# Will this change to a Trainium2 kernel pass its check?

The kernel runs 3 model parts in a row (internlm, longf, tinymoe) on the 8 cores of one Trainium2 chip. It is written with Tile and Bass and kept as a source tree under src/, which a build step joins into one file. The check builds it, runs it in the instruction-level simulator with the race detector on, and compares the outputs with a reference. The source before the change passes.

## The change

~~~diff
--- a/src/common/order.py
+++ b/src/common/order.py
@@ -6,4 +6,7 @@
         engine.nop().then_inc(self.sems[n], 1)
     def hold(self, queue, n):
         queue.wait_ge(self.sems[n], 1)
+    def hold_sends(self, n):
+        with self.tc.tile_critical(name=f"hold_{n}", done={}):
+            self.hold(self.tc.nc.gpsimd, n)
 
--- a/src/common/softmax.py
+++ b/src/common/softmax.py
@@ -1,16 +1,15 @@
 from src.common.types import ALU, FN, FREE
 def exponents(nc, weights, scores, scale, small):
-    low, bias, total = (small[:, n, :] for n in range(3))
     for n, score in enumerate(scores):
-        nc.vector.reduce_max(low[:, n : n + 1], score, axis=FREE, negate=True)
-    nc.vector.tensor_single_scalar(bias, low, scale, ALU.mult)
-    for n, score in enumerate(scores):
-        one = slice(n, n + 1)
-        nc.scalar.activation(weights[n], score, FN.Exp, bias=bias[:, one], scale=scale, accum_out=total[:, one])
+        low, bias, total = (small[:, m, n : n + 1] for m in range(3))
+        nc.vector.reduce_max(low, score, axis=FREE, negate=True)
+        nc.vector.tensor_single_scalar(bias, low, scale, ALU.mult)
+        nc.scalar.activation(weights[n], score, FN.Exp, bias=bias, scale=scale, accum_out=total)
 def normalize(nc, weights, small):
-    nc.vector.reciprocal(small[:, 3, :], small[:, 2, :])
     for n, tile in enumerate(weights):
-        nc.vector.tensor_scalar_mul(tile, tile, small[:, 3, n : n + 1])
+        total, inverse = (small[:, m, n : n + 1] for m in (2, 3))
+        nc.vector.reciprocal(inverse, total)
+        nc.vector.tensor_scalar_mul(tile, tile, inverse)
 def softmax(nc, weights, scores, scale, small):
     exponents(nc, weights, scores, scale, small)
     normalize(nc, weights, small)
--- a/src/schedule.py
+++ b/src/schedule.py
@@ -102,7 +102,9 @@
             lambda: own.finish(k, self.link, p),
         )
         return {
+            "mark": lambda n: k.marks.pass_by(k.nc.tensor, n),
             "mark_sent": lambda n: k.marks.pass_by(k.nc.gpsimd, n),
+            "hold_sends": lambda n: k.marks.hold_sends(n),
             "late_consts": lambda: k.consts.late(),
             "warm": lambda n: keep_warm(k.nc, k.flips.take("warm", [P, 512], F32)[:], p.w_o[:, 0, 0:512], 2 * n),
             "near_consts": lambda: near.constants(k, p),
--- a/src/score.py
+++ b/src/score.py
@@ -38,7 +38,9 @@
 own_lift = step("own_lift")
 own_lower = step("own_lower")
 spread_norm = step("spread_norm")
+mark = step("mark")
 mark_sent = step("mark_sent")
+hold_sends = step("hold_sends")
 warm = step("warm")
 load_heads = step("load_heads")
 load_biases = step("load_biases")
@@ -66,23 +68,23 @@
     flip_weights(3), turn(4), mix(3), flip_heads(4), begin_weights(4), near_out(1), near_out(2), end_weights(4), near_out(3),
 )
 CROSSING = (
-    mark_sent(1), load_lift(0, 1, after=1), load_lower(0, after=1), links(0), near_consts(),
-    flip2(0), project2(0), flip2(1), flip_heads2(0), project2(1), flip2(2),
-    store_near(1, 2, 3), flip_heads2(1), project2(2), flip_weights(4), flip_heads2(2),
+    links(0), near_consts(), flip2(0), project2(0), flip2(1), flip_heads2(0), project2(1), flip2(2), mark(1),
+    load_lift(0, 1, after=1), store_near(1, 2, 3), flip_heads2(1), project2(2), flip_weights(4), flip_heads2(2),
 )
 LONGF = (
-    near_attend(0), mix(4), near_attend(1), near(0), near_attend(2), near_attend(3), mark_sent(2), load_lift(1, after=2),
-    flip_rows(), weigh2(0), far_out(1), far_out(2), near_out(4),
+    near_attend(0), mix(4), near_attend(1), near(0), warm(2), near_attend(2), near_attend(3),
+    flip_rows(), weigh2(0), mark(2), load_lift(1, after=2), load_lower(0, after=2), far_out(1), far_out(2), near_out(4),
     near(1), far_out(3), near(2), near_out(0), near(3), near(4), near(5), near(6),
     flip2(3), project2(3), load_small(),
     near(7), mark_sent(3), load_lower(1, after=3), load_lift(2), flip_heads2(3), far_out(4), far_out(0), load_own(),
     near(8), store_near(4), links(1),
 )
 TINYMOE = (
-    flip3(), flip_weights2(0), weigh2(1), mix2(0), lift(0, 0), scales(), flip_weights2(1), weigh2(2), lift(0, 1), mix2(1),
-    factors(), flip_weights2(2), weigh2(3), lift(0, 2), mix2(2), lift(0, 3), flip_weights2(3), mix2(3), own(0), gate(0),
-    load_lower(2), load_lift(3), lift(1), gate(1), load_lift(4), spread_norm(0), spread_norm(1), send_far(),
-    lower(0), load_lower(3), own(1), lift(2), own(2), gate(2), lower(1), load_lower(4), store_far(), expert(3), expert(4),
+    flip3(), flip_weights2(0), weigh2(1), mix2(0), lift(0, 0), lift(0, 1), scales(), flip_weights2(1), weigh2(2), lift(0, 2),
+    mix2(1), lift(0, 3), load_lift(3), factors(), flip_weights2(2), weigh2(3), lift(1, 0), mix2(2), lift(1, 1),
+    flip_weights2(3), mix2(3), own(0), load_lower(2), gate(0), lift(1, 2), lift(1, 3), load_lift(4), gate(1),
+    spread_norm(0), spread_norm(1), lower(0), load_lower(3), own(1), lift(2), own(2), gate(2), lower(1), load_lower(4),
+    expert(3), expert(4), mark(4), hold_sends(4), send_far(), store_far(),
     own_lift(0), own_lift(1), own_lift(2), own_lower(0), own_lower(1), own_lower(2), own_lower(3), own_lower(4),
     own_lower(5), own(3), lower(4), finish(0), own(4), finish(1), finish(2),
 )
~~~

## Review

The change moves marks, loads and sends in src/score.py and adds hold_sends in src/common/order.py. What do the steps in src/schedule.py call, and how are links and loads created there?

~~~text
$ cat -n src/schedule.py | sed -n '1,80p'
1	from contextlib import ExitStack
2	from src import score
3	from src.common.exchange import exchange
4	from src.common.pe import keep_warm
5	from src.common.program import Program
6	from src.common.types import F32, P
7	from src.internlm import attention as attention1
8	from src.internlm import loads as loads1
9	from src.internlm import output as output1
10	from src.internlm import qkv as qkv1
11	from src.internlm import tokens as tokens1
12	from src.internlm.config import STEPS as STEPS1
13	from src.internlm.config import TILES as TILES1
14	from src.internlm.plan import Plan as Plan1
15	from src.longf import attention as attention2
16	from src.longf import loads as loads2
17	from src.longf import near, own
18	from src.longf import params as params2
19	from src.longf import qkv as qkv2
20	from src.longf import tokens as tokens2
21	from src.longf.plan import Plan as Plan2
22	from src.tinymoe import experts as experts3
23	from src.tinymoe import loads as loads3
24	from src.tinymoe import output as output3
25	from src.tinymoe import tokens as tokens3
26	from src.tinymoe.pipeline import Pipeline
27	from src.tinymoe.plan import Plan as Plan3
28	QUARTER = STEPS1 // 4
29	LATER_SENDS = 12
30	class Schedule:
31	    def __init__(self, k):
32	        self.k, self.core, self.pool_core = k, k.nc.sync.partition_id(), k.nc.gpsimd.partition_id()
33	        self.one, self.two, self.three = Plan1(k), Plan2(k), Plan3(k)
34	        self.links = ExitStack()
35	        self.link = self.mark = None
36	        self.steps = self.internlm() | self.longf() | self.tinymoe()
37	    def connect(self, outs, sends, stream=None, spare=0):
38	        self.links.close()
39	        self.link = self.links.enter_context(exchange(self.k.tc, outs, sends, stream, spare))
40	    def play(self, steps):
41	        for step in steps:
42	            self.mark = step.after
43	            self.steps[step.name](*step.numbers)
44	    def load(self, loads):
45	        self.k.stream.load(loads, self.mark)
46	    def begin(self):
47	        self.load(loads1.first_loads(self.k, self.one))
48	        self.connect([t[:] for t in self.one.mix_all[:-1] + [self.one.y_near[i] for i in (1, 2, 3)]], 2 * TILES1 - 3, spare=LATER_SENDS)
49	    def internlm(self):
50	        k, p = self.k, self.one
51	        return {
52	            "load_w_o": lambda: self.load(loads1.output_loads(k, p, self.pool_core)),
53	            "stats": lambda i: tokens1.statistics(k, p, i, self.pool_core),
54	            "flip": lambda i: tokens1.flip_tokens(k, p, i),
55	            "fold": lambda c: tokens1.fold_gain(k, p, c),
56	            "project": lambda i, q: qkv1.project(k, p, i, range(q * QUARTER, (q + 1) * QUARTER)),
57	            "turn": lambda i: qkv1.turn_heads(k, p, i),
58	            "flip_heads": lambda i: qkv1.flip_heads(k, p, i),
59	            "weigh": lambda i: attention1.weigh(k, p, i),
60	            "begin_weights": lambda i: attention1.begin_weights(k, p, i),
61	            "end_weights": lambda i: attention1.end_weights(k, p, i),
62	            "flip_weights": lambda i: attention1.flip_weights(k, p, i),
63	            "mix": lambda i: attention1.mix_values(k, self.link, p, i),
64	            "near_out": lambda i: output1.project_near(k, self.link, p, i),
65	            "far_out": lambda i: output1.project_far(k, p, i),
66	            "send_far": lambda: output1.send_far(self.link, p),
67	            "store_near": lambda *tiles: output1.store_near(k, p, tiles),
68	            "store_far": lambda: output1.store_far(k, self.link, p),
69	        }
70	    def longf(self):
71	        k, p = self.k, self.two
72	        def near_links():
73	            arrivals = (p.near_mix_all, p.near_parts, p.near_sum, self.one.mix_all[-1], self.one.y_near[4])
74	            self.connect([t[:] for t in arrivals], 5, "near")
75	        def last_links():
76	            arrivals = (p.mix_all, p.midT_all, p.parts, self.three.parts, self.three.y_all, self.one.y_far)
77	            self.connect([t[:] for t in arrivals], 7, "last")
78	        group = attention2.near_group()
79	        tile = attention2.tile_group
80	        near_steps = (
~~~

The step table around line 102 of src/schedule.py lies past the lines read so far. Which calls stand behind each step name?

~~~text
$ cat -n src/schedule.py | sed -n '81,160p'
81	            lambda: near.begin_projection(k, p, self.one),
82	            lambda: near.end_projection(k, p),
83	            lambda: near.norm_mid(k, p),
84	            lambda: near.flip_mid(k, p),
85	            lambda: near.lift(k, p),
86	            lambda: near.begin_lower(k, p),
87	            lambda: near.lower(k, self.link, p),
88	            lambda: near.sum_parts(k, self.link, p),
89	            lambda: near.finish(k, p),
90	        )
91	        near_attention = (
92	            lambda: attention2.score_heads(k, p, group),
93	            lambda: attention2.soften(k, p, group),
94	            lambda: attention2.flip_weights(k, p, group),
95	            lambda: (attention2.mix_values(k, p, group, p.near_mix[:]), attention2.gather_near(self.link, p)),
96	        )
97	        own_steps = (
98	            lambda: attention2.scatter_own(self.link, p),
99	            lambda: own.project(k, p),
100	            lambda: own.gather_mid(k, self.link, p),
101	            lambda: own.scatter_parts(self.link, p),
102	            lambda: own.finish(k, self.link, p),
103	        )
104	        return {
105	            "mark_sent": lambda n: k.marks.pass_by(k.nc.gpsimd, n),
106	            "late_consts": lambda: k.consts.late(),
107	            "warm": lambda n: keep_warm(k.nc, k.flips.take("warm", [P, 512], F32)[:], p.w_o[:, 0, 0:512], 2 * n),
108	            "near_consts": lambda: near.constants(k, p),
109	            "flip_rows": lambda: params2.flip_rows(k, p),
110	            "spread_norm": lambda n: own.spread_norm(k, p, n),
111	            "flip2": lambda j: tokens2.flip_tokens(k, p, self.one, j),
112	            "project2": lambda j: qkv2.project(k, p, j),
113	            "flip_heads2": lambda j: qkv2.flip_heads(k, p, j),
114	            "links": lambda n: (near_links, last_links)[n](),
115	            "load_heads": lambda: self.load(loads2.head_loads(k, p, self.pool_core)),
116	            "load_biases": lambda: self.load(loads2.bias_loads(k, p, self.core)),
117	            "load_rows": lambda: self.load(loads2.row_loads(k, p)),
118	            "load_own": lambda: loads2.load_own_rows(k, p, self.one),
119	            "weigh2": lambda j: attention2.weigh(k, p, tile(j)),
120	            "flip_weights2": lambda j: attention2.flip_weights(k, p, tile(j)),
121	            "mix2": lambda j: attention2.mix_values(k, p, tile(j), p.mix[:, j * 128 : (j + 1) * 128]),
122	            "near_attend": lambda n: near_attention[n](),
123	            "near": lambda n: near_steps[n](),
124	            "own": lambda n: own_steps[n](),
125	            "own_lift": lambda f: own.lift(k, p, f),
126	            "own_lower": lambda s: own.lower(k, p, s),
127	        }
128	    def tinymoe(self):
129	        k, p = self.k, self.three
130	        sums, hidden = {}, {}
131	        def lift(x, *quarters):
132	            for quarter in quarters or range(4):
133	                experts3.lift(k, p, x, quarter, sums.setdefault(x, []))
134	        def gate(x):
135	            hidden[x] = experts3.gate(k, p, x, sums[x])
136	        pipeline = Pipeline(k.tc)
137	        def step(x):
138	            hidden[x] = pipeline.step(k, p, x, hidden[x - 1], self.sums)
139	        def lower(x):
140	            if x == 0:
141	                self.sums = experts3.output_banks(k)
142	            experts3.lower(k, p, x, hidden[x], self.sums)
143	        last_steps = (
144	            lambda: (output3.partial(k, p, self.sums), output3.scatter(self.link, p)),
145	            lambda: output3.finish(k, self.link, p),
146	            lambda: self.link.collect([self.two.landed, p.landed], lambda: (own.store_output(k, self.two), output3.store(k, p))),
147	        )
148	        return {
149	            "load_small": lambda: self.load(loads3.small_loads(k, p)),
150	            "load_lift": lambda x, *which: self.load(loads3.lift_loads(k, p, x, which or (0, 1))),
151	            "load_lower": lambda x: self.load(loads3.lower_loads(k, p, x)),
152	            "flip3": lambda: tokens3.flip_tokens(k, p, self.two),
153	            "scales": lambda: tokens3.scales(k, p),
154	            "factors": lambda: tokens3.factors(k, p),
155	            "lift": lift,
156	            "gate": gate,
157	            "lower": lower,
158	            "expert": step,
159	            "finish": lambda n: last_steps[n](),
160	        }
~~~

The step tables show that lift and gate share the sums dictionary, and gate, lower and expert the hidden one. How does the plan in src/tinymoe/plan.py place the lift and lower weights whose loads move?

~~~text
$ cat -n src/tinymoe/plan.py | sed -n '1,42p'
1	from src.common.arena import A, B, C, D
2	from src.common.memory import GATHERED, WORK, WORK_END
3	from src.common.types import BF16, CORES, F32, P
4	from src.tinymoe.config import COLUMNS, EXPERTS, HIDDEN, HIDDEN_STEPS, SOURCE_WIDTH, STEPS, TOKENS, WIDTH
5	MATRIX = 12_288
6	PLACES = (
7	    (A, "attn1-moe", A + 2 * MATRIX, "attn1-moe"),
8	    (B, "load-moe", B + 2 * MATRIX, "crit2-moe"),
9	    (C + MATRIX, "ffn2-moe", C, "moe"),
10	    (A, "moe2", A + 2 * MATRIX, "moe2"),
11	    (B, "moe2", B + 2 * MATRIX, "moe2"),
12	)
13	class Plan:
14	    def __init__(self, k):
15	        a = k.arena
16	        self.gate, self.up, self.down = [], [], []
17	        for lift, lift_life, lower, lower_life in PLACES:
18	            self.gate.append(a.sbuf("gate", [P, STEPS, HIDDEN], BF16, lift, lift_life))
19	            self.up.append(a.sbuf("up", [P, STEPS, HIDDEN], BF16, lift + MATRIX, lift_life))
20	            self.down.append(a.sbuf("down", [P, HIDDEN_STEPS, WIDTH], BF16, lower, lower_life))
21	        s = k.area(WORK + 2048, WORK_END - 1760)
22	        self.gated = s.ring("gated", [P, HIDDEN_STEPS, TOKENS], F32, 2, "moe-moe2")
23	        self.lifted = s.ring("lifted", [P, HIDDEN_STEPS, TOKENS], F32, 2, "moe-moe2")
24	        self.hT = s.take("hT", [P, STEPS, TOKENS], BF16, "moe-moe2")
25	        self.root = s.take("root3", [P, TOKENS], F32, "moe-moe2")
26	        self.factor = s.take("factor", [P, EXPERTS, TOKENS], F32, "moe-moe2")
27	        source = SOURCE_WIDTH // P
28	        d = k.area(D + 3520, GATHERED)
29	        self.scale = d.take("scale3", [TOKENS, 1], F32, "moe")
30	        self.high = d.take("high", [TOKENS, 1], BF16, "moe")
31	        self.low = d.take("low", [TOKENS, 1], F32, "moe")
32	        self.scales = d.take("scales", [TOKENS, 2, TOKENS], BF16, "moe")
33	        self.yT = d.take("yT", [P, source, TOKENS], BF16, "moe")
34	        self.squares = d.take("squares", [P, source, TOKENS], BF16, "moe")
35	        self.hidden = k.area(D, D + 1536).ring("hidden3", [P, HIDDEN_STEPS, TOKENS], BF16, 2, "moe-moe2")
36	        self.gain = s.take("gain3", [P, STEPS // 2, 2], BF16, "attn2-moe2")
37	        self.gates = s.take("gates", [TOKENS, EXPERTS], BF16, "attn2-moe2")
38	        s = k.area(GATHERED, GATHERED + 10_240)
39	        self.parts = s.take("parts3", [TOKENS, CORES, COLUMNS], BF16, "ffn2-out")
40	        self.y_all = s.take("y3_all", [TOKENS, CORES, COLUMNS], BF16, "ffn2-out")
41	        self.total = s.take("total3", [TOKENS, COLUMNS], BF16, "ffn2-out")
42	        self.part = a.sbuf("part3", [TOKENS, WIDTH], BF16, C, "moe2-out")
~~~

The plan puts gate and up of expert 3 on the bytes of expert 0 at A, expert 4 on expert 1 at B, and the lower weights of expert 2 at C. Since two quarters of lift(1) now precede gate(0), which PSUM banks do lift, gate and lower take in src/tinymoe/experts.py?

~~~text
$ cat -n src/tinymoe/experts.py | sed -n '1,40p'
1	from src.common.pe import chain
2	from src.common.types import ALU, F32, FN, P
3	from src.tinymoe.config import BANK_COLUMNS, EXPERTS, HIDDEN_STEPS, SOURCE_WIDTH, STEPS, TOKENS, WIDTH
4	def lift_banks(k, count=2):
5	    return [k.lifts.take("lift", [P, HIDDEN_STEPS, TOKENS], F32) for _ in range(count)]
6	def lift_matrix(k, plan, w, bank, steps):
7	    for f in steps:
8	        last = chain(k.nc, bank[:, f, :], [(w[:, s, f * P : (f + 1) * P], plan.hT[:, s, :]) for s in range(STEPS)])
9	    return last
10	def lift(k, plan, x, quarter, sums):
11	    which, half = divmod(quarter, 2)
12	    if half == 0:
13	        sums += lift_banks(k, 1)
14	    lift_matrix(k, plan, (plan.gate, plan.up)[which][x], sums[which], (2 * half, 2 * half + 1))
15	def gate(k, plan, x, sums):
16	    nc = k.nc
17	    gated, lifted, hidden = plan.gated.take(), plan.lifted.take(), plan.hidden.take()
18	    wide = [P, HIDDEN_STEPS, TOKENS]
19	    nc.vector.tensor_tensor(gated[:], sums[0][:], plan.root[:].unsqueeze(1).to_broadcast(wide), ALU.mult)
20	    nc.scalar.activation(gated[:], gated[:], FN.Silu)
21	    nc.vector.tensor_tensor(lifted[:], sums[1][:], plan.factor[:, x, :].unsqueeze(1).to_broadcast(wide), ALU.mult)
22	    nc.vector.tensor_tensor(hidden[:], gated[:], lifted[:], ALU.mult)
23	    return hidden
24	def lower(k, plan, x, hidden, sums):
25	    for c, bank in enumerate(sums):
26	        for f in range(HIDDEN_STEPS):
27	            columns = plan.down[x][:, f, c * BANK_COLUMNS : (c + 1) * BANK_COLUMNS]
28	            first, last = (x, f) == (0, 0), (x, f) == (EXPERTS - 1, HIDDEN_STEPS - 1)
29	            end = k.nc.tensor.matmul(bank[:], lhsT=hidden[:, f, :], rhs=columns, start=first, stop=last, skip_group_check=True)
30	        if x == 0:
31	            residual(k, plan, c, bank)
32	    return end
33	def residual(k, plan, c, bank):
34	    for at in range(0, BANK_COLUMNS, 2 * P):
35	        s = (c * BANK_COLUMNS + at) // (2 * P) % (SOURCE_WIDTH // (2 * P))
36	        for b in range(2):
37	            out = bank[:, at + b : at + 2 * P : 2]
38	            k.nc.tensor.matmul(out, lhsT=plan.yT[:, 2 * s + b, :], rhs=k.consts.eighth[:], start=False, stop=False, skip_group_check=True)
39	def output_banks(k):
40	    return [k.arena.psum("down3", [TOKENS, BANK_COLUMNS], F32, bank) for bank in (1, 6, 7)][: WIDTH // BANK_COLUMNS]
~~~

Lift takes one bank from k.lifts at quarters 0 and 2, and output_banks takes banks 1, 6 and 7 by number when lower(0) plays; in the new order lift(1, 0) draws from k.lifts before gate(0) reads the two banks of lift(0). How many banks does src/common/program.py give k.lifts, and which others does it share with flips and the rest?

~~~text
$ cat -n src/common/program.py | sed -n '1,27p'
1	from src.common.arena import END, SMALL, Area, Arena, Banks
2	from src.common.consts import Consts
3	from src.common.order import Marks
4	from src.common.stream import Stream
5	CONSTANTS_END = SMALL + 1088
6	class Program:
7	    def __init__(self, tc, ins, outs, stack):
8	        self.tc, self.nc, self.ins, self.outs = tc, tc.nc, ins, outs
9	        self.arena = Arena(tc, stack)
10	        self.consts = Consts(self.nc, Area(self.arena, SMALL, CONSTANTS_END))
11	        self.marks = Marks(tc)
12	        self.stream = Stream(tc, self.marks)
13	        self.flips = Banks(self.arena, [0, 1])
14	        self.pairs = Banks(self.arena, [2, 3])
15	        self.wide = Banks(self.arena, [2, 3, 4, 5], width=2)
16	        self.turns = Banks(self.arena, [5, 4])
17	        self.mixes = Banks(self.arena, [5])
18	        self.heads = Banks(self.arena, [6, 7])
19	        self.outputs = Banks(self.arena, [7, 6])
20	        self.near = Banks(self.arena, [2, 3], width=2)
21	        self.scores = Banks(self.arena, [4, 5, 0, 1, 4, 5, 4, 5, 4, 5])
22	        self.sums = Banks(self.arena, [6, 7])
23	        self.lifts = Banks(self.arena, [2, 3, 2, 3, 4, 5, 2, 3, 4, 5])
24	        self.lone = Banks(self.arena, [0])
25	        self.own = Banks(self.arena, [4, 5, 0])
26	    def area(self, start=CONSTANTS_END, end=END):
27	        return Area(self.arena, start, end)
~~~

k.lifts lists banks 2, 3, 2, 3, 4, 5, 2, 3, 4, 5 in turn, so by lines 5 to 14 of src/tinymoe/experts.py lift(1, 0) takes the bank of lift(0, 0) if no one else draws first. Who else takes from lifts, and which banks do the interleaved steps take?

~~~text
$ grep -rnE 'lift_banks|k\.(flips|pairs|wide|turns|mixes|heads|outputs|near|scores|sums|lifts|lone|own)\.take|arena\.psum' src
src/tinymoe/tokens.py:9:        bank, mine = k.flips.take("flip", [P, SOURCE_STEPS // 2, TOKENS], BF16), range(b, SOURCE_STEPS, 2)
src/tinymoe/tokens.py:19:    total = k.sums.take("squares", [TOKENS, 1], F32)
src/tinymoe/tokens.py:30:    root = k.sums.take("root", [P, TOKENS], F32)
src/tinymoe/tokens.py:33:    factor = k.sums.take("factor", [P, EXPERTS, TOKENS], F32)
src/tinymoe/experts.py:4:def lift_banks(k, count=2):
src/tinymoe/experts.py:5:    return [k.lifts.take("lift", [P, HIDDEN_STEPS, TOKENS], F32) for _ in range(count)]
src/tinymoe/experts.py:13:        sums += lift_banks(k, 1)
src/tinymoe/experts.py:40:    return [k.arena.psum("down3", [TOKENS, BANK_COLUMNS], F32, bank) for bank in (1, 6, 7)][: WIDTH // BANK_COLUMNS]
src/tinymoe/pipeline.py:3:from src.tinymoe.experts import lift_banks, lift_matrix, lower
src/tinymoe/pipeline.py:12:        banks, gated, lifted, hidden = lift_banks(k), plan.gated.take(), plan.lifted.take(), plan.hidden.take()
src/schedule.py:107:            "warm": lambda n: keep_warm(k.nc, k.flips.take("warm", [P, 512], F32)[:], p.w_o[:, 0, 0:512], 2 * n),
src/internlm/tokens.py:30:        bank = k.flips.take("flip", [P, HALF, P], BF16)
src/internlm/output.py:7:    out = k.outputs.take("proj", [P, x.shape[-1]], F32)
src/internlm/qkv.py:7:        plan.projected[i] = k.heads.take("qkv", [P, QKV], F32)
src/internlm/qkv.py:34:    bank = k.flips.take("flip", [P, TURNED, P], BF16)
src/common/arena.py:55:        return self.arena.psum(name, shape, dtype, bank)
src/longf/params.py:8:    bank = k.flips.take("flip", [P, BLOCKS, 8], BF16)
src/longf/tokens.py:9:    bank = k.flips.take("flip", [P, STEPS, P], BF16)
src/longf/near.py:23:    out = plan.near_out = k.near.take("near_out", BANKS, F32)
src/longf/near.py:34:        bank = k.flips.take("flip", [P, STEPS // 2, NEAR], BF16)
src/longf/near.py:41:    bank = k.sums.take("near_hidden", [P, HIDDEN_STEPS, NEAR], F32)
src/longf/near.py:49:    out = plan.near_down = k.near.take("near_down", BANKS, F32)
src/longf/own.py:10:    out = k.lone.take("out2", [P, HALF], F32)
src/longf/own.py:19:    bank = k.lone.take("flip", [P, BLOCKS, P], BF16)
src/longf/own.py:28:    out = k.sums.take("spread", [P, HALF], F32)
src/longf/own.py:34:    bank = k.own.take("hidden2", [P, TOKENS], F32)
src/longf/own.py:38:    bank = k.own.take("down2", [P, TOKENS], F32)
src/longf/own.py:49:    bank = k.lone.take("rows", [P, BLOCKS, P], F32)
src/longf/attention.py:23:    out = k.scores.take("score2", [group.count, width], F32)
src/longf/attention.py:44:        bank = k.flips.take("flip", [P, len(group.keys), group.count], BF16)
src/longf/attention.py:51:    sums = k.sums.take("mix2", [P, group.count], F32)
src/longf/qkv.py:7:    out = k.sums.take("qkv2", [P, QKV], F32)
src/longf/qkv.py:12:    bank = k.flips.take("flip", [P, 2, P], BF16)
~~~

The grep shows k.lifts drawn in lift_banks (src/tinymoe/experts.py line 5), which is called at line 13 there and at line 12 of src/tinymoe/pipeline.py. The lines read so far place tiles by explicit offset or bank but do not show how Tile treats a place that an earlier tile still holds. Which pages in docs/ speak of overlapping tiles, release and waits on a slot, so that lift(1, 0) ahead of gate(0) on bank 2 can be judged?

~~~text
$ grep -rnE 'overlap|offset=|releas|deadlock|tile_critical|program order|alloc_semaphore' docs
(library or docs, not printed)
~~~

The docs grep pointed to docs/trainium-docs/programming-models/02-tile.md. What happens to an earlier tile whose bytes a new tile writes before its last read in traced order?

~~~text
$ cat -n docs/trainium-docs/programming-models/02-tile.md | sed -n '46,124p'
(library or docs, not printed)
~~~

Line 48 says of tiles placed with offset= that the first write on shared bytes waits for the last use of the tiles written there earlier, and line 110 that Tile keeps dependencies, not the traced order. With the banks placed so, lift(1, 0) waits for gate(0). How does a critical section with done order its waits, as hold_sends passes done={}?

~~~text
$ cat -n docs/trainium-docs/programming-models/02-tile.md | sed -n '124,192p'
(library or docs, not printed)
~~~

Line 177 says that a done= section can run ahead of earlier ordinary code that a wait in its body needs, without a NoSync dependency on that code or, within its limits, a no_sync_barrier right before the section; line 184 says that inside a manual_schedule region each listed engine, or every engine without engines=, keeps its traced order. This leaves open which engines keep traced order in this kernel. Where does src/ name manual_schedule, add_manual_dep, no_sync_barrier, priority or a scheduler, and which engines are listed there?

~~~text
$ grep -rnE 'manual_schedule|add_manual_dep|no_sync|issue_after|priority|scheduler|TileContext|wait_inc|\.play\(' src
src/schedule.py:162:    with tc.manual_schedule():
src/schedule.py:166:            s.play(steps)
src/common/first.py:29:                handle.wait_inc(sem, gain, acquire=landings)
src/common/exchange.py:11:        self.handle.wait_inc(sem, got, acquire=[out])
~~~

Line 162 of src/schedule.py opens manual_schedule without engines, so by the docs every engine keeps its own traced order inside the region; the change traces lift(1, 0), then mix2(2), then gate(0). Which engines do the steps mix2, flip_weights2 and weigh2 in src/longf/attention.py use for copying PSUM?

~~~text
$ cat -n src/longf/attention.py | sed -n '18,61p'
18	        return [(0, plan.near_mask)]
19	    own = group.queries.start // P
20	    return [(n * P, k.consts.since if key < own else k.consts.upto) for n, key in enumerate(group.keys) if key != own]
21	def score(k, plan, group, h):
22	    width = len(group.keys) * P
23	    out = k.scores.take("score2", [group.count, width], F32)
24	    mine = slice(h * HEAD, (h + 1) * HEAD)
25	    keys = plan.qkT[mine, 1, group.keys[0] * P : (group.keys[-1] + 1) * P]
26	    k.nc.tensor.matmul(out[:], lhsT=plan.qkT[mine, 0, group.queries], rhs=keys, start=True, stop=False)
27	    adds = masks(k, plan, group)
28	    for last, (at, mask) in enumerate(adds, 1):
29	        pair = (k.consts.ident[: group.count, : group.count], mask[:])
30	        chain(k.nc, out[:, at : at + mask.shape[-1]], [pair], start=False, stop=last == len(adds))
31	    return out
32	def score_heads(k, plan, group):
33	    plan.scored[group] = [score(k, plan, group, h)[:] for h in range(HEADS)]
34	def soften(k, plan, group):
35	    tiles = plan.weighted[group] = [plan.weights.take() for _ in range(HEADS)]
36	    flat = [t[: group.count].rearrange("t j r -> t (j r)")[:, : len(group.keys) * P] for t in tiles]
37	    softmax(k.nc, flat, plan.scored[group], SCALE, plan.small.take()[: group.count])
38	def weigh(k, plan, group):
39	    score_heads(k, plan, group)
40	    soften(k, plan, group)
41	def flip_weights(k, plan, group):
42	    turned = []
43	    for h, engine in enumerate(("dve", "act")):
44	        bank = k.flips.take("flip", [P, len(group.keys), group.count], BF16)
45	        weights = plan.weighted[group][h]
46	        flip(k.nc, bank, [weights[: group.count, n, :] for n in range(len(group.keys))], k.consts.ident)
47	        turned.append(plan.weightsT.take())
48	        copy(k.nc, engine, turned[h][:, : len(group.keys), : group.count], bank[:])
49	    plan.weighted[group] = turned
50	def mix_values(k, plan, group, out):
51	    sums = k.sums.take("mix2", [P, group.count], F32)
52	    for h in range(HEADS):
53	        at = 2 * HEADS * HEAD + h * HEAD
54	        turned = plan.weighted[group][h]
55	        pairs = [(plan.qkv[:, key, at : at + HEAD], turned[:, n, : group.count]) for n, key in enumerate(group.keys)]
56	        chain(k.nc, sums[h * HEAD : (h + 1) * HEAD, :], pairs)
57	    copy(k.nc, "act", out, sums[:])
58	def gather_near(link, plan):
59	    link.gather(plan.near_mix_all[:], plan.near_mix[:], "R e t -> S e R t")
60	def scatter_own(link, plan):
61	    link.scatter(plan.mix_all[:], plan.mix[:], "R e (S t) -> S e R t")
~~~

flip_weights2(3) copies its first bank on vector (lines 43 to 48) after PE flips that follow lift(1, 0), while gate(0) reads later on vector. Which lines anywhere in docs/trainium-docs/programming-models/02-tile.md speak of a slot's last use or of a cycle in the order under manual_schedule?

~~~text
$ grep -rnE 'last use|last read|[Dd]eadlock|cycle|never (free|releas)|hang|too few bufs|releas.*slot|slot.*releas' docs/trainium-docs/programming-models/02-tile.md
(library or docs, not printed)
~~~

Line 206 of that page says that under manual_schedule the compile stops with a deadlock where the pool slot wanted by one instruction is freed only by another one written later on the same engine. Its deadlock rule speaks of a slot freed later on the same engine, so it does not settle a cycle over PE and vector.

## Verdict

1. The change plays lift(1, 0) and lift(1, 1) between weigh2(3) and flip_weights2(3), ahead of gate(0); before, gate(0) came first.
2. src/common/program.py line 23 lists banks 2, 3, 2, 3 first for k.lifts, and experts.py lines 12 and 13 draw one at quarters 0 and 2. lift(0) takes banks 2 and 3, so lift(1, 0) takes bank 2.
3. gate(0) reads bank 2 on vector (experts.py line 19). By the Tile page, line 48, lift(1, 0) waits for that last use if the banks are placed with offset=.
4. schedule.py line 162 puts every engine under manual_schedule. On vector, the copy of flip_weights2(3) (longf/attention.py lines 43 to 48) stands before gate(0). It needs flips that stand after lift(1, 0), likely on PE (the flip helper was not read).
5. The ring closes: lift(1, 0) waits for gate(0), gate(0) stands behind the copy, the copy waits for flips behind lift(1, 0). Line 206 of the page covers a slot that the same engine frees further on, not a ring over two engines, so the deadlock is drawn from the steps above.
6. Expert 3 loads over A after lift(0, 3), and expert 4 over B after lift(1, 3) (plan.py PLACES), each behind the traced readers of gate and up.
7. Still open: the softmax split, the gpsimd order around hold_sends(4), and the late send_far. None removes the ring.

Forecast: deadlock.

## The check

~~~text
tile_stack_internlm_longf_tinymoe.py: 39 modules, 1423 lines
E   concourse.bass_interp.DeadlockException: Deadlock detected!
E   Tile lift_291_2186 (needed by I-2187, InstMatmult from src/common/pe.py:6) is waiting for a slot of tag 'lift_291' (without tag= or offset=, a tile's tag is its name) of pool 'banks' (bufs=1); live tiles on the bytes of that tag's free slots: lift_267_1974.
E   If tiles on the same bytes must be live at the same time, give one of them other bytes, for example with offset= or a larger ring window.
Core 0 deadlocked waiting for tile slot lift_291_2186 (space=PSUM, bytes=262144, tag=Some("lift_291_banks_100")) in I-2187
(cores stuck: [0]; every core's waits and its program are in check.log)
1 failed
~~~

## Finding the cause

By the build's message, lift_291 waits for a slot on the bytes of live tile lift_267, so the two stand on one bank. Since lift(1) should move to another bank pair, how does src/tinymoe/pipeline.py use its pair, and does expert(3) depend on the banks of lift(2)?

~~~text
$ cat -n src/tinymoe/pipeline.py | sed -n '1,37p'
1	from src.common.types import ALU, FN, P
2	from src.tinymoe.config import HIDDEN_STEPS, TOKENS
3	from src.tinymoe.experts import lift_banks, lift_matrix, lower
4	WIDE = [P, HIDDEN_STEPS, TOKENS]
5	class Pipeline:
6	    def __init__(self, tc):
7	        self.lifted, self.scaled, self.opened, self.closed, self.lowered = (
8	            tc.alloc_semaphore(f"expert_{name}") for name in ("lifted", "scaled", "opened", "closed", "lowered")
9	        )
10	    def step(self, k, plan, x, before, sums):
11	        nc = k.nc
12	        banks, gated, lifted, hidden = lift_banks(k), plan.gated.take(), plan.lifted.take(), plan.hidden.take()
13	        matrices = (plan.gate[x], plan.up[x])
14	        done = {
15	            (self.lifted, 2): list(matrices),
16	            (self.scaled, 2): [*banks, plan.root, plan.factor],
17	            (self.opened, 1): [],
18	            (self.closed, 1): [gated, lifted, hidden],
19	            (self.lowered, 1): [plan.down[x - 1], before, *sums, plan.hT],
20	        }
21	        with k.tc.tile_critical(name=f"expert_{x}", done=done):
22	            for w, bank in zip(matrices, banks):
23	                lift_matrix(k, plan, w, bank, range(HIDDEN_STEPS)).then_inc(self.lifted, 1)
24	            lower(k, plan, x - 1, before, sums).then_inc(self.lowered, 1)
25	            self._open(nc, plan, x, banks, gated, lifted, hidden)
26	        return hidden
27	    def _open(self, nc, plan, x, banks, gated, lifted, hidden):
28	        root, factor = (t.unsqueeze(1).to_broadcast(WIDE) for t in (plan.root[:], plan.factor[:, x, :]))
29	        nc.vector.wait_ge(self.lifted, 1)
30	        nc.vector.tensor_tensor(gated[:], banks[0][:], root, ALU.mult).then_inc(self.scaled, 1)
31	        nc.scalar.wait_ge(self.scaled, 1)
32	        nc.scalar.activation(gated[:], gated[:], FN.Silu).then_inc(self.opened, 1)
33	        nc.vector.wait_ge(self.lifted, 2)
34	        nc.vector.tensor_tensor(lifted[:], banks[1][:], factor, ALU.mult).then_inc(self.scaled, 1)
35	        nc.vector.wait_ge(self.scaled, 2)
36	        nc.vector.wait_ge(self.opened, 1)
37	        nc.vector.tensor_tensor(hidden[:], gated[:], lifted[:], ALU.mult).then_inc(self.closed, 1)
~~~

Each expert step draws its pair at line 12 and lists it under scaled in done at line 16, and expert(3) takes, as before, the hidden tile of gate(2), which reads the banks of lift(2). Where does lib/concourse/tile.py treat done, as hold_sends passes it empty?

~~~text
$ grep -rnE '\bdone( is|:| or|=| and|\))|if (not )?done|def tile_critical' lib/concourse/tile.py
(nothing)
~~~

The fix moves lift(1) to banks 4 and 5, where k.own and k.scores also lie by lines 21 and 25 of src/common/program.py. Which steps in src/longf/own.py take k.own, k.lone and k.sums, and when are those banks last read?

~~~text
$ cat -n src/longf/own.py | sed -n '8,63p'
8	LAST = ("g_m", "b_m")
9	def project(k, plan):
10	    out = k.lone.take("out2", [P, HALF], F32)
11	    k.nc.tensor.matmul(out[:], lhsT=k.consts.ident[:], rhs=plan.x_own[:], start=True, stop=False, skip_group_check=True)
12	    pairs = [(k.consts.row(ROW_O, ROWS, OWN), plan.rows[:]), *((plan.mix_all[:, r, :], plan.w_o[:, r, :]) for r in range(WORKERS))]
13	    for n, (lhsT, w) in enumerate(pairs):
14	        for h in range(2):
15	            columns, last = w[:, h * HALF : (h + 1) * HALF], n == len(pairs) - 1
16	            k.nc.tensor.matmul(out[h * OWN : (h + 1) * OWN, :], lhsT=lhsT, rhs=columns, start=False, stop=last, skip_group_check=True)
17	    standardize_pairs(k.nc, plan.wide[:], out[:], EPS, plan.scratch.take(), k.consts.half[:])
18	def gather_mid(k, link, plan):
19	    bank = k.lone.take("flip", [P, BLOCKS, P], BF16)
20	    flip(k.nc, bank, cut(plan.wide[:]), k.consts.ident)
21	    for s in range(STEPS):
22	        h, b = divmod(s, BLOCKS)
23	        gain, bias = norm_of(plan, "a", s)
24	        scale_and_shift(k.nc, ("dve", "act")[h], plan.midT[:, s, :], bank[:, b, h * OWN : (h + 1) * OWN], gain, bias)
25	    link.gather(plan.midT_all[:], plan.midT[:], "R p s t -> S p R s t")
26	    k.nc.vector.tensor_single_scalar(plan.eighth[:], plan.params[:, 0:STEPS, ROW_DOWN], 1.0 / CORES, ALU.mult)
27	def spread_norm(k, plan, n):
28	    out = k.sums.take("spread", [P, HALF], F32)
29	    for h in range(2):
30	        row = k.consts.row(ROW_NORMS + NORMS.index(LAST[n]), ROWS, OWN)
31	        chain(k.nc, out[h * OWN : (h + 1) * OWN, :], [(row, plan.rows[:, h * HALF : (h + 1) * HALF])])
32	    copy(k.nc, "act", plan.norms[:, n, :], out[:])
33	def lift(k, plan, f):
34	    bank = k.own.take("hidden2", [P, TOKENS], F32)
35	    chain(k.nc, bank[:], [(plan.w_up[:, s, f * P : (f + 1) * P], plan.midT_all[:, :, s, :]) for s in range(STEPS)])
36	    k.nc.scalar.activation(plan.hidden[:, f, :], bank[:], FN.Gelu_apprx_tanh, bias=up_bias(plan, f))
37	def lower(k, plan, s):
38	    bank = k.own.take("down2", [P, TOKENS], F32)
39	    chain(k.nc, bank[:], [(plan.w_down[:, f, s * P : (s + 1) * P], plan.hidden[:, f, :]) for f in range(HIDDEN_STEPS)])
40	    sums, bias = bank[:].rearrange("p (r t) -> p r t", t=OWN), plan.eighth[:, s : s + 1]
41	    if s % 2:
42	        k.nc.scalar.activation(plan.part[:, :, s, :], sums, FN.Identity, bias=bias)
43	    else:
44	        k.nc.vector.tensor_scalar_add(plan.part[:, :, s, :], sums, bias)
45	def scatter_parts(link, plan):
46	    link.scatter(plan.parts[:], plan.part[:].rearrange("p r s t -> p r (s t)"), "R p S c -> S p R c")
47	def finish(k, link, plan):
48	    add_parts(k.nc, plan.total[:].rearrange("p s t -> p (s t)"), plan.parts[:])
49	    bank = k.lone.take("rows", [P, BLOCKS, P], F32)
50	    for s in range(STEPS):
51	        h, b = divmod(s, BLOCKS)
52	        pairs = [(t[:, s, :], k.consts.ident[:]) for t in (plan.midT, plan.total)]
53	        chain(k.nc, bank[h * OWN : (h + 1) * OWN, b, :], pairs)
54	    standardize_pairs(k.nc, plan.wide[:], bank[:].rearrange("p b c -> p (b c)"), EPS, plan.scratch.take(), k.consts.half[:])
55	    for out, op, n in ((plan.wide, ALU.mult, 0), (plan.y, ALU.add, 1)):
56	        k.nc.vector.tensor_tensor(out[:], plan.wide[:], plan.norms[:, n, :], op)
57	    plan.landed = link.to_first([plan.midT_all[:]], [(lambda rank: plan.midT_all[:, rank], plan.y[:].rearrange("p (s t) -> p s t", s=STEPS))])
58	def store_output(k, plan):
59	    rows = k.outs[1][:, :].rearrange("(r t) (h c) -> h t r c", t=OWN, h=2)
60	    for h in range(2):
61	        half = slice(h * OWN, (h + 1) * OWN)
62	        k.nc.sync.dma_start(out=rows[h][:, 0, :], in_=plan.y[half, :])
63	        k.nc.scalar.dma_start(out=rows[h][:, 1:, :], in_=plan.midT_all[half, 1:].rearrange("p r s t -> p r (s t)"))
~~~

The two tiles of the message have only been matched by their names so far. Where does check.log name lift_267, lift_291 and the instructions that the stuck engines wait in?

~~~text
$ grep -rnE 'lift_267|lift_291|waiting|I-2187|live tiles' check.log
2:Core 0, ins I-2188, InstMatmult from src/common/pe.py:6 deadlocked waiting for instruction I-2187, InstMatmult from src/common/pe.py:6 to start in instruction I-2188
3:Core 0, ins I-2189, InstMatmult from src/common/pe.py:6 deadlocked waiting for instruction I-2188, InstMatmult from src/common/pe.py:6 to start in instruction I-2189
4:Core 0, ins I-2190, InstMatmult from src/common/pe.py:6 deadlocked waiting for instruction I-2189, InstMatmult from src/common/pe.py:6 to start in instruction I-2190
5:Core 0, ins I-2191, InstMatmult from src/common/pe.py:6 deadlocked waiting for instruction I-2190, InstMatmult from src/common/pe.py:6 to start in instruction I-2191
6:Core 0, ins I-2192, InstMatmult from src/common/pe.py:6 deadlocked waiting for instruction I-2191, InstMatmult from src/common/pe.py:6 to start in instruction I-2192
7:Core 0, ins I-2193, InstMatmult from src/common/pe.py:6 deadlocked waiting for instruction I-2192, InstMatmult from src/common/pe.py:6 to start in instruction I-2193
8:Core 0, ins I-2194, InstMatmult from src/common/pe.py:6 deadlocked waiting for instruction I-2193, InstMatmult from src/common/pe.py:6 to start in instruction I-2194
9:Core 0, ins I-2195, InstMatmult from src/common/pe.py:6 deadlocked waiting for instruction I-2194, InstMatmult from src/common/pe.py:6 to start in instruction I-2195
10:Core 0, ins I-2196, InstMatmult from src/common/pe.py:6 deadlocked waiting for instruction I-2195, InstMatmult from src/common/pe.py:6 to start in instruction I-2196
11:Core 0, ins I-2197, InstMatmult from src/common/pe.py:6 deadlocked waiting for instruction I-2196, InstMatmult from src/common/pe.py:6 to start in instruction I-2197
12:Core 0, ins I-2198, InstMatmult from src/common/pe.py:6 deadlocked waiting for instruction I-2197, InstMatmult from src/common/pe.py:6 to start in instruction I-2198
13:Core 0, ins I-2199, InstMatmult from src/common/pe.py:6 deadlocked waiting for instruction I-2198, InstMatmult from src/common/pe.py:6 to start in instruction I-2199
14:Core 0, ins I-2200, InstMatmult from src/common/pe.py:6 deadlocked waiting for instruction I-2198, InstMatmult from src/common/pe.py:6 to start in instruction I-2200
15:Core 0, ins I-2200, InstMatmult from src/common/pe.py:6 deadlocked waiting for instruction I-2199, InstMatmult from src/common/pe.py:6 to start in instruction I-2200
16:Core 0, ins I-2201, InstMatmult from src/common/pe.py:6 deadlocked waiting for instruction I-2198, InstMatmult from src/common/pe.py:6 to start in instruction I-2201
17:Core 0, ins I-2201, InstMatmult from src/common/pe.py:6 deadlocked waiting for instruction I-2200, InstMatmult from src/common/pe.py:6 to start in instruction I-2201
18:Core 0, ins I-2202, InstMatmult from src/common/pe.py:6 deadlocked waiting for instruction I-2198, InstMatmult from src/common/pe.py:6 to start in instruction I-2202
[cut]
~~~

The grep gave chains of matmuls behind I-2187 in check.log, while own.py showed k.own drawn at lines 34 and 38, the own_lift and own_lower steps that src/score.py plays after expert(4). Does the build accept lift(1) on banks 4 and 5?

The build stops at I-2187, a matmul of tile lift_291 that waits for the bytes of live tile lift_267. src/common/program.py line 23 gives lifts the banks 2, 3, 2, 3 first, so the first bank of lift(1), drawn at src/tinymoe/experts.py line 13, is the first bank of lift(0). The change plays lift(1, 0) in TINYMOE ahead of gate(0), which reads that bank on vector (experts.py line 19). The manual_schedule region of src/schedule.py keeps each engine in traced order. The vector copy of flip_weights2(3) stands before gate(0) and needs flips traced behind lift(1, 0), likely on PE. PE thus waits for gate(0), and gate(0) waits behind PE. Before the change gate(0) came first.

~~~diff
--- a/src/common/program.py
+++ b/src/common/program.py
@@ -20,7 +20,7 @@
         self.near = Banks(self.arena, [2, 3], width=2)
         self.scores = Banks(self.arena, [4, 5, 0, 1, 4, 5, 4, 5, 4, 5])
         self.sums = Banks(self.arena, [6, 7])
-        self.lifts = Banks(self.arena, [2, 3, 2, 3, 4, 5, 2, 3, 4, 5])
+        self.lifts = Banks(self.arena, [2, 3, 4, 5, 2, 3, 4, 5, 2, 3])
         self.lone = Banks(self.arena, [0])
         self.own = Banks(self.arena, [4, 5, 0])
     def area(self, start=CONSTANTS_END, end=END):
~~~

The build likely passes the lift banks: lift(1) takes banks 4 and 5, whose score readers are traced earlier, and lift(2) takes 2 and 3 after gate(0). The check likely passes; the open risk is the gpsimd hold with done={} and the late send_far.

~~~text
tile_stack_internlm_longf_tinymoe.py: 39 modules, 1423 lines
Relative error of output 0 in the simulator: 3.731e-03
Relative error of output 1 in the simulator: 7.041e-03
Relative error of output 2 in the simulator: 8.213e-03
1 passed
~~~

## Why

In src/common/program.py, lifts began with banks 2, 3, 2, 3, so lift(1, 0) drew bank 2, which lift(0, 0) had drawn and gate(0) reads on vector. The change traces lift(1, 0) ahead of gate(0). Inside the manual_schedule region of src/schedule.py, the vector copy of flip_weights2(3) is traced before gate(0) and needs flips, likely on PE, traced behind lift(1, 0). The build stopped with lift_291 waiting for the bytes of live lift_267. With only the bank list of lifts changed, the check passed; this bears out the shared bank but does not isolate each link of the ring. In these runs, lift(1, 0) traced ahead of gate(0) failed on a bank that gate(0) still had to read and held on bank 4; on the shared bank, it held with gate(0) traced first.

Read before the verdict: src/schedule.py:1-80, src/schedule.py:81-160, src/tinymoe/plan.py:1-42, src/tinymoe/experts.py:1-40, src/common/program.py:1-27, docs/trainium-docs/programming-models/02-tile.md:46-124, docs/trainium-docs/programming-models/02-tile.md:124-192, src/longf/attention.py:18-61.
